# Will this change to a Trainium2 kernel pass its check?

The kernel runs 3 model parts in a row (pe, gru, lumina) on the 8 cores of one Trainium2 chip. It is written with Tile and Bass and kept as a source tree under src/, which a build step joins into one file. The check builds it, runs it in the instruction-level simulator with the race detector on, and compares the outputs with a reference. The source before the change passes.

## The change

~~~diff
--- a/src/lumina/plan.py
+++ b/src/lumina/plan.py
@@ -64,7 +64,7 @@
     ("l_y", V0 + 29696, (P, 12, 32), BF, "l_down", "end"),
     ("l_yn", V0 + 30464, (32, 1536), BF, "l_down", "end"),
 )
-AFTER_TRUNK = ("l_recv", "l_h2all", "l_PT", "l_lnr", "l_rl", "l_m2", "l_send", "l_x2", "l_x2b", "l_c", "l_sq2", "l_rstd", "l_h2", "l_hid", "l_sg", "l_c2", "l_y", "l_yn", "g_yT")
+AFTER_TRUNK = ("l_h2all", "l_x2", "l_x2b", "l_c", "l_sq2", "l_rstd", "l_h2", "l_hid", "l_sg", "l_c2", "l_y", "l_yn", "g_yT")
 def trunk_use(rows):
     return [row[0] for row in rows if row[0] not in AFTER_TRUNK]
 HEADS_USE = ("k_mats", "k_minus", "pe_y0", "g_hT", "g_w_o", "g_b_o", "g_yT", "l_qa", "l_ka", "l_va", "l_m2", "l_PT", "l_lnr", "l_rl", "l_mix", "l_w_o", "l_send", "l_recv")
--- a/src/schedule.py
+++ b/src/schedule.py
@@ -44,8 +44,7 @@
         turns, v = project.run(k, folded, angles.mark, ones, lambda: marks.extend(mlp.last_rows(k, y, banks.of("rows0_last"))))
         y0_last.send(k, 0, 128, sb.pe_y0n[:, 0, 896:1024], (k.act, marks[0]))
         y0_last.send(k, 128, 32, sb.pe_y0n[0:32, 1, 896:1024], (k.act, marks[1]))
-    early = gru.Early(k, g)
-    with passage(k, "heads", plan.HEADS_USE):
+        early = gru.Early(k, g)
         lumina.weigh_heads(k, turns, v, early)
     def send_early():
         mark = early.rows()
~~~

## Review

The change moves gru.Early and lumina.weigh_heads into the preceding passage in src/schedule.py and drops six names from AFTER_TRUNK in src/lumina/plan.py. The question is which passage encloses the moved lines and what runs before and after it.

~~~text
$ cat -n src/schedule.py | sed -n '1,80p'
1	from concourse import mybir
2	from src.common import banks, tables
3	from src.common.results import Rows
4	from src.common.sections import passage
5	from src.common.warm import warm
6	from src.gru import layer as gru
7	from src.gru.output import rows as rows_of
8	from src.lumina import enter, fold, plan, project
9	from src.lumina import layer as lumina
10	from src.lumina import mlp as mlp_of_lumina
11	from src.pe import layer as pe
12	from src.pe import mlp
13	def run(k):
14	    with k.tc.manual_schedule(engines={mybir.EngineType.SP}):
15	        stages(k)
16	def stages(k):
17	    sb = k.sb
18	    y0, y0_last, y1 = Rows(k, "y0", 160, 896), Rows(k, "y0_last", 160, 128), Rows(k, "y1", 96, 768)
19	    y2 = [Rows(k, "y2a", 32, 768), Rows(k, "y2b", 32, 768)]
20	    with passage(k, "trunk", plan.trunk_use(sb.rows), (), (y0, y0_last, y1)):
21	        y, last_product, entry, angles = pe.run(k)
22	        angles.spread(k)
23	        ones, folded, y0_rows = enter.blank(k), fold.Fold(k), mlp.RowsOf(k, y, banks.of("rows0"))
24	        g, late = gru.run(k, entry, lambda: lumina.prefetch_late(k), folded, angles.make)
25	        x, free = enter.norm_and_send(k, g, late, lambda: y0_rows.turn(range(3)))
26	        folded.scale()
27	        folded.weights()
28	        last = rows_of(k, sb.l_xT[:, 0:6], (k.dve, x), banks.of("rows1_late"), sb.g_y1[:, 1], k.act)
29	        y0_rows.turn(range(3, 7))
30	        wide, narrow = y0_rows.copy(slice(0, 896))
31	        for line, mark in free:
32	            k.pe.after(line, mark)
33	        project.seed(k, folded, (0,))
34	        k.pe.after(k.act, last)
35	        mlp.output_chunk(k, y, 7, *last_product())
36	        k.pe.after(k.act, narrow)
37	        project.seed(k, folded, (1,))
38	        enter.blank_rows(k)
39	        k.x.arrived(k.pool, "nall")
40	        y0.send(k, 0, 128, sb.pe_y0n[:, 0, 0:896], (k.act, wide))
41	        y0.send(k, 128, 32, sb.pe_y0n[0:32, 1, 0:896], (k.act, narrow))
42	        y1.send(k, 64, 32, sb.g_y1[0:32, 1], (k.act, last))
43	        marks = []
44	        turns, v = project.run(k, folded, angles.mark, ones, lambda: marks.extend(mlp.last_rows(k, y, banks.of("rows0_last"))))
45	        y0_last.send(k, 0, 128, sb.pe_y0n[:, 0, 896:1024], (k.act, marks[0]))
46	        y0_last.send(k, 128, 32, sb.pe_y0n[0:32, 1, 896:1024], (k.act, marks[1]))
47	    early = gru.Early(k, g)
48	    with passage(k, "heads", plan.HEADS_USE):
49	        lumina.weigh_heads(k, turns, v, early)
50	    def send_early():
51	        mark = early.rows()
52	        warm(k, banks.of("warm_wo2"), 7)
53	        k.x.arrived(k.pool, "att1")
54	        y1.send(k, 0, 64, sb.g_y1[0:64, 0], mark)
55	    with passage(k, "middle", plan.MIDDLE_USE, (y0, y0_last, y1)):
56	        x2 = lumina.middle(k, x, send_early)
57	        for out in (y0, y0_last, y1):
58	            out.arrived(k, k.sp)
59	        k.x.arrived(k.sp, "h2b")
60	        warm(k, banks.of("warm_wo2"), 12)
61	        tables.use(k, tables.SILU)
62	    y0.store(k, k.outs[0], 10, slice(0, 896))
63	    y0_last.store(k, k.outs[0], 10, slice(896, 1024))
64	    y1.store(k, k.outs[1], 6)
65	    with passage(k, "tail", plan.TAIL_USE, y2[:1], y2[1:]):
66	        mlp_of_lumina.run(k, x2, lambda part, rows, ready: y2[part].send(k, 0, 32, rows, ready))
67	        k.x.departed(k.pool, k.x.sent)
68	        y2[0].arrived(k, k.sp)
69	    y2[0].store(k, k.outs[2], 2, slice(0, 768))
70	    with passage(k, "last", (), y2[1:]):
71	        y2[1].arrived(k, k.sp)
72	    y2[1].store(k, k.outs[2], 2, slice(768, 1536), (k.nc.sync, k.nc.scalar))
~~~

Line 48 of src/schedule.py, before the change, opens the passage named heads behind trunk; the change drops it and its body joins trunk. The question is what a passage in src/common/sections.py does at its entry and exit.

~~~text
$ cat -n src/common/sections.py | sed -n '1,80p'
1	from contextlib import contextmanager
2	@contextmanager
3	def passage(k, name, uses, rows=(), sends=()):
4	    lines = (k.pe, k.act, k.dve, k.pool) if uses else ()
5	    done = {(r.got, 1): [r.buf[:, :, :]] for r in rows}
6	    if uses:
7	        fin = k.tc.alloc_semaphore(f"fin_{name}")
8	        done[fin, len(lines)] = [*k.sb.whole(uses), *(r.buf[:, :, :] for r in sends)]
9	    with k.tc.tile_critical(name=name, done=done):
10	        yield
11	        for line in lines:
12	            line.after(line, line.n)
13	            line.e.nop().then_inc(fin, 1)
~~~

src/common/sections.py lines 4 to 13 show four engines each waiting on themselves and incrementing a fin semaphore to 4, with done naming the listed tiles. src/schedule.py line 9 imports src/lumina/layer.py, and line 49 calls its weigh_heads. The question is what it calls, and in which order.

~~~text
$ cat -n src/lumina/layer.py | sed -n '1,80p'
1	from src.lumina import attention, enter, load, output
2	def prefetch_early(k):
3	    for key, out, in_ in load.output_weights(k):
4	        k.stream.push(key, out, in_, [(k.pe, k.up_done[7])])
5	def prefetch_late(k):
6	    for key, pieces in load.mlp_weights(k):
7	        k.stream.pieces(key, pieces, [(k.pe, k.down_done)], 3)
8	class Angles:
9	    def __init__(self, k):
10	        self.batch, self.mark = enter.load_angles(k), None
11	    def spread(self, k):
12	        self.turn = enter.spread_angles(k, self.batch)
13	    def make(self):
14	        self.mark = self.turn()
15	def weigh_heads(k, turns, v, early):
16	    mixed = attention.run(k, turns, v, early.seed, early.make)
17	    early.keep()
18	    output.partials(k, mixed)
19	def middle(k, x, idle):
20	    return output.finish(k, x, idle)
~~~

The done map of src/common/sections.py lines 5 to 9 is handed to tile_critical, and AFTER_TRUNK keeps g_yT excluded from trunk. The question is what docs say on done and tile_critical.

~~~text
$ grep -rnE 'done=|tile_critical' docs
(library or docs, not printed)
~~~

The question is what exactly happens with left-out tensors.

~~~text
$ cat -n docs/trainium-docs/programming-models/02-tile.md | sed -n '116,172p'
(library or docs, not printed)
~~~

02-tile.md line 160 answers: a left-out hand-placed tensor such as g_yT keeps the drains with a warning and its access waits for earlier work; line 118 says bodies get no internal waits. src/lumina/layer.py line 16 delegates to attention.run. The question is which tiles, banks and waits attention uses.

~~~text
$ cat -n src/lumina/attention.py | sed -n '1,80p'
1	from src.common import banks, softmax
2	from src.common.names import ACT, AXIS, P
3	from src.lumina.config import HEADS, SCALE, TILES, TOKENS
4	BANKS_MAX, BANKS_ROW, BANKS_SCORE, BANKS_OUT = (banks.of(n) for n in ("l_max", "l_row", "l_score", "l_out"))
5	def run(k, turns, v, beside, idle):
6	    nc, sb = k.nc, k.sb
7	    maxima, rows, probs, done = {}, {}, {}, {}
8	    turns[2].hold(k.pe)
9	    k.pe.after(k.act, v)
10	    for h in range(HEADS):
11	        ps = sb.bank(BANKS_MAX[h])
12	        for t in range(TILES):
13	            inst = nc.tensor.matmul(ps[:, t * TOKENS : (t + 1) * TOKENS], lhsT=sb.l_qa[:, h, t * P : (t + 1) * P], rhs=sb.l_ka[:, h], start=True, stop=True)
14	        k.dve.after(k.pe, k.pe.mark(inst))
15	        maxima[h] = k.dve.mark(nc.vector.reduce_max(out=sb.l_m2[:, 2 * h : 2 * h + 2], in_=ps.rearrange("p (t n) -> p t n", t=TILES), axis=AXIS.X))
16	    ring = softmax.Pass(BANKS_ROW)
17	    for h in range(HEADS):
18	        copier = (k.act, k.act, k.dve)[h]
19	        rows[h] = copier, softmax.max_rows(k, sb.l_m2[:, 2 * h : 2 * h + 2], maxima[h], TILES, ring, sb.l_qa[64:65, h], copier)
20	    for h in range(HEADS):
21	        ps = sb.bank(BANKS_SCORE[h])
22	        k.pe.after(*rows[h])
23	        for t in range(TILES):
24	            inst = nc.tensor.matmul(ps[:, t * TOKENS : (t + 1) * TOKENS], lhsT=sb.l_ka[:, h, t * P : (t + 1) * P], rhs=sb.l_qa[:, h], start=True, stop=True)
25	        k.act.after(k.pe, k.pe.mark(inst))
26	        probs[h] = k.act.mark(nc.scalar.activation(out=sb.l_PT[:, h].rearrange("p t n -> p (t n)"), in_=ps, func=ACT.Exp, scale=SCALE))
27	    for h in range(HEADS):
28	        k.pe.after(k.dve, maxima[h])
29	        beside(h)
30	        for t in range(TILES):
31	            done[h] = softmax.value_unit(k, sb.bank(BANKS_OUT[h])[:, 0:TOKENS], sb.l_va[:, t, h], sb.l_PT[:, h, t], probs[h], t == 0, t == TILES - 1)
32	    idle()
33	    mixed = {}
34	    for group in ((0, 1), (2,)):
35	        slot = group[0] // 2
36	        for h in group:
37	            mine, sums = softmax.halves(h == 1)
38	            k.act.after(k.pe, done[h])
39	            inst = softmax.log(k, sb.l_lnr[mine, slot], sb.bank(BANKS_OUT[h])[sums, 0:TOKENS])
40	        k.act.chain(inst)
41	        rows = slice(0, 64 * len(group))
42	        k.dve.after(k.act, k.act.mark(softmax.inverse(k, sb.l_rl[rows, slot], sb.l_lnr[rows, slot])))
43	        for h in group:
44	            mine = softmax.halves(h == 1)[0]
45	            k.dve.after(k.pe, done[h])
46	            mixed[h] = k.dve.mark(nc.vector.tensor_mul(sb.l_mix[mine, h // 2], sb.bank(BANKS_OUT[h])[mine, 0:TOKENS], sb.l_rl[mine, slot]))
47	    return mixed
~~~

src/lumina/layer.py line 18 delegates to output.partials after early.keep. The question is which tiles, sends and waits partials and finish use.

~~~text
$ cat -n src/lumina/output.py | sed -n '1,80p'
1	from src.common import banks, consts, norm
2	from src.common.names import P
3	from src.common.warm import warm
4	from src.lumina import mod, reduce
5	from src.lumina.config import EPS, GATE_A, KC, OWN, PARTS, SHIFT_M, TOKENS, WIDTH
6	BANKS, BANKS_SUM, BANKS_NORM, BANK_SPARE = (banks.of(n) for n in ("part", "sum", "l_norm", "warm_wo2"))
7	def partials(k, mixed):
8	    nc, sb = k.nc, k.sb
9	    spreads, banks_of = [], lambda m: sb.bank(BANKS[m % 4])[:, 0:TOKENS]
10	    for i in range(2):
11	        k.stream.wait(k.pe, f"l_w_o{i}")
12	    def product(m, chunk):
13	        if m >= 4 and chunk == 0:
14	            k.pe.after(*spreads[m - 4])
15	        for h in ((0, 1), (2,))[chunk]:
16	            k.pe.after(k.dve, mixed[h])
17	        w = sb.l_w_o[:, chunk, m * P : (m + 1) * P]
18	        return nc.tensor.matmul(banks_of(m), lhsT=w, rhs=sb.l_mix[:, chunk], start=chunk == 0, stop=chunk == 1)
19	    for m in range(4):
20	        product(m, 0)
21	    for m in range(KC):
22	        if m >= 4:
23	            product(m, 0)
24	        mark = k.pe.mark(product(m, 1))
25	        spreads.append(reduce.spread(k, m, banks_of(m), mark))
26	        reduce.send(k, "att", spreads, "nall")
27	def finish(k, x_mark, idle):
28	    nc, sb = k.nc, k.sb
29	    idle()
30	    k.dve.after(k.dve, x_mark)
31	    for part, chunks in enumerate(PARTS):
32	        x2 = sb.l_x2[:, chunks]
33	        reduce.gated(k, "att", part, BANKS_SUM[part], GATE_A, x2)
34	        k.dve.mark(nc.vector.tensor_add(sb.l_x2b[:, chunks], x2, sb.l_xT[:, chunks]))
35	        x2_mark = k.dve.mark(nc.vector.tensor_add(x2, x2, sb.l_xT[:, chunks]))
36	    def gather(part, mark):
37	        chunks = PARTS[part]
38	        k.pool.after(k.dve, mark)
39	        k.x.gather(f"h2{'ab'[part]}", sb.l_h2all[:, :, chunks].rearrange("p r c t -> p r (c t)"), sb.l_h2[:, chunks].rearrange("p c t -> p (c t)"), (k.pool, "att1"))
40	    steps = norm.short_norm(
41	        k, x2_mark, sb.l_x2[:, :, :], sb.l_x2b[:, :, :], (k.dve, x2_mark - 1), sb.l_c[:, :, :], sb.l_sq2[:, :, :], sb.l_rstd[:, 1], sb.l_rstd[:, 0], KC, OWN, WIDTH,
42	        consts.eps(k, EPS), BANKS_NORM, sb.l_h2[:, :, :], sb.l_g2[:, :], mod.vector(k, SHIFT_M, 0, KC), PARTS, gather,
43	    )
44	    for count in (4, 8):
45	        next(steps)
46	        warm(k, BANK_SPARE, count)
47	    norm.finish(steps)
48	    return x2_mark
~~~

Hazards: PSUM banks shared across the vanished edge, and drain waits that may cycle. The question is which banks meet.

~~~text
$ cat -n src/common/banks.py | sed -n '1,80p'
1	from src.common.stages import STAGES
2	ROWS = (
3	    ("tile", (0, 1), "start", "qkv", ()),
4	    ("q", (2,), "start", "qkv", ()),
5	    ("k", (3,), "start", "qkv", ()),
6	    ("pair", (4, 5), "start", "qkv", ()),
7	    ("v", (6,), "start", "qkv", ()),
8	    ("spare", (7,), "start", "qkv", ()),
9	    ("max", (0, 1, 2), "att", "att", ()),
10	    ("max_first", (1, 2, 3, 4), "att", "att", ("max",)),
11	    ("score", (3, 4, 5), "att", "att", ("max_first",)),
12	    ("out", (6, 7), "att", "att", ()),
13	    ("own", (1, 2), "att", "att", ("max", "max_first")),
14	    ("mod", (0,), "att", "att", ("max",)),
15	    ("wo", (0, 1, 2, 3), "wo", "wo", ()),
16	    ("norm_b", (0, 1), "wo", "wo", ("wo",)),
17	    ("wo_b", (6,), "wo", "wo", ()),
18	    ("norm", (4, 5), "wo", "wo", ()),
19	    ("warm_wo", (3,), "wo", "wo", ("wo",)),
20	    ("up", (0, 1, 2, 3, 6, 7, 4, 5), "up", "up", ()),
21	    ("down", (0, 1, 2, 3), "down", "down", ()),
22	    ("rows0", (4, 7), "gru_out", "gru_out", ()),
23	    ("gate_rx", (0, 1), "gru", "gru", ()),
24	    ("gate_z", (2, 3), "gru", "gru", ()),
25	    ("gate_h", (4,), "gru", "gru", ()),
26	    ("state", (5, 6), "down", "gru", ()),
27	    ("warm_gru", (7,), "gru", "gru", ()),
28	    ("shift", (7, 3), "gru", "gru", ("gate_z", "warm_gru")),
29	    ("angles", (1,), "gru", "gru", ("gate_rx",)),
30	    ("late", (1, 3), "gru", "gru_out", ("gate_rx", "gate_z", "shift", "angles")),
31	    ("norm_x", (0, 2), "gru_out", "l_in", ()),
32	    ("rows1_late", (5,), "gru_out", "l_in", ()),
33	    ("down_last", (5,), "l_in", "l_in", ("rows1_late",)),
34	    ("warm_in", (3,), "l_in", "l_in", ()),
35	    ("pack", (0, 1, 2), "l_qkv", "l_qkv", ()),
36	    ("mean", (3, 4), "l_qkv", "l_qkv", ()),
37	    ("rows0_last", (5,), "l_qkv", "l_qkv", ()),
38	    ("l_v", (6, 7), "l_qkv", "l_qkv", ()),
39	    ("l_score", (0, 1, 2), "l_att", "l_att", ()),
40	    ("l_max", (3, 4, 5), "l_att", "l_att", ()),
41	    ("l_out", (3, 4, 5), "l_att", "l_att", ("l_max",)),
42	    ("l_row", (6, 7), "l_att", "l_att", ()),
43	    ("warm_att", (7,), "l_att", "l_att", ("l_row",)),
44	    ("early", (7,), "l_att", "l_att", ("l_row", "warm_att")),
45	    ("part", (0, 1, 2, 6), "l_wo", "l_wo", ()),
46	    ("sum", (7, 0), "l_wo", "l_wo", ("part",)),
47	    ("rows1_early", (2,), "l_wo", "l_wo", ("part",)),
48	    ("l_norm", (3, 4), "l_wo", "l_wo", ()),
49	    ("warm_wo2", (5,), "l_wo", "l_wo", ()),
50	    ("gate", (0, 2), "l_ff", "l_ff", ()),
51	    ("gated", (1, 6), "l_ff", "l_ff", ()),
52	    ("part2", (3, 4, 5, 7), "l_down", "l_down", ()),
53	    ("sum2", (0, 6), "l_down", "l_down", ()),
54	    ("rows2", (1, 2), "l_down", "l_down", ()),
55	)
56	def checked(rows):
57	    stage, table = STAGES.index, {}
58	    for i, (name, banks, first, last, _) in enumerate(rows):
59	        for other, others, a, b, _ in rows[:i]:
60	            meet = stage(first) <= stage(b) and stage(a) <= stage(last) and set(banks) & set(others)
61	            assert not meet or other in rows[i][4], (other, name)
62	        table[name] = banks
63	    return table
64	TABLE = checked(ROWS)
65	def of(name):
66	    banks = TABLE[name]
67	    return banks[0] if len(banks) == 1 else banks
~~~

src/lumina/attention.py lines 8 and 9 wait for turns[2] and the v mark before the first bank write. The question is which banks project.run uses last and what turns and v cover.

~~~text
$ cat -n src/lumina/project.py | sed -n '1,80p'
1	from src.common import banks, consts, norm, rope, vectors
2	from src.common.names import ACT, ALU, P
3	from src.lumina.config import EPS, TOKENS, XC
4	BANKS, BANKS_MEAN, BANKS_V = banks.of("pack"), banks.of("mean"), banks.of("l_v")
5	def packs(k):
6	    sb, low, high = k.sb, slice(0, 64), slice(64, 128)
7	    return (
8	        ("lumina_gq", [(low, sb.l_qa[0:64, 0], k.act), (high, sb.l_qa[0:64, 1], k.dve)]),
9	        ("lumina_gk", [(low, sb.l_ka[0:64, 0], k.act), (high, sb.l_ka[0:64, 1], k.dve)]),
10	        ("lumina_gqk", [(low, sb.l_qa[0:64, 2], k.act), (high, sb.l_ka[0:64, 2], k.dve)]),
11	    )
12	def seed(k, fold, tiles):
13	    for i in range(3) if 0 in tiles else ():
14	        fold.seed(k.sb.bank(BANKS[i])[:, 0:TOKENS], i * P, P, True)
15	    for t in tiles:
16	        fold.seed(k.sb.bank(BANKS_V[t])[:, 0:192], 384, 192, False)
17	def product(k, i, fold):
18	    nc, sb = k.nc, k.sb
19	    ps = sb.bank(BANKS[i])[:, 0:TOKENS]
20	    for c in range(XC):
21	        k.pe.after(k.dve, fold.folded[0, c])
22	        inst = nc.tensor.matmul(ps, lhsT=sb.l_w_qkv[:, c, i * P : (i + 1) * P], rhs=sb.l_nall[:, :, c], start=False, stop=(c == XC - 1), skip_group_check=True)
23	    raw = k.pe.mark(inst)
24	    k.act.after(k.pe, raw)
25	    return raw, k.act.mark(nc.scalar.activation(out=sb.l_sq[:, i], in_=ps, func=ACT.Square))
26	def head_norm(k, i, raw, square, gain):
27	    nc, sb = k.nc, k.sb
28	    ms = sb.bank(BANKS_MEAN[i % 2])[:, 0:TOKENS]
29	    k.pe.after(k.act, square)
30	    mean = k.pe.mark(nc.tensor.matmul(ms, lhsT=sb.k_head[:, :], rhs=sb.l_sq[:, i], start=True, stop=True))
31	    m = norm.root(k, BANKS_MEAN[i % 2], TOKENS, mean, 1, consts.eps(k, EPS), sb.l_ln[:, i], sb.l_rs[:, i])
32	    k.dve.after(k.pe, raw)
33	    k.dve.after(k.act, m)
34	    return k.dve.mark(nc.vector.scalar_tensor_tensor(out=sb.l_qg[:, i], in0=sb.bank(BANKS[i])[:, 0:TOKENS], scalar=vectors.col(k, gain), in1=sb.l_rs[:, i], op0=ALU.mult, op1=ALU.mult))
35	def values(k, fold, t):
36	    nc, sb = k.nc, k.sb
37	    ps = sb.bank(BANKS_V[t])[:, 0:192]
38	    for c in range(XC):
39	        k.pe.after(k.dve, fold.folded[1, c])
40	        for i in range(4):
41	            rows = ps[32 * i : 32 * i + 32]
42	            inst = nc.tensor.matmul(rows, lhsT=sb.l_nall[:, 4 * t + i, c], rhs=sb.l_w_qkv[:, c, 384:576], start=False, stop=(c == XC - 1), skip_group_check=True)
43	    k.act.after(k.pe, k.pe.mark(inst))
44	    for head in range(3):
45	        at = 64 * (head % 2)
46	        inst = nc.scalar.copy(sb.l_va[:, t, head, at : at + 64], ps[:, 64 * head : 64 * head + 64])
47	    return k.act.mark(inst)
48	def turn(k, i, mark):
49	    return rope.add(k, mark, BANKS[i], TOKENS, k.sb.l_t1[:, i], k.sb.l_t2[:, i], packs(k)[i][1])
50	def angled(k, i, normed):
51	    sb = k.sb
52	    return rope.products(k, sb.l_qg[:, i], (k.dve, normed), sb.l_cosT[:, :], sb.l_sinT[:, :], sb.l_t1[:, i], sb.l_t2[:, i], None)
53	def run(k, fold, tables, ones, beside):
54	    gains = [gain for gain, _ in packs(k)]
55	    k.dve.after(k.act, tables)
56	    k.act.after(k.pool, ones)
57	    k.x.arrived(k.pe, "nall")
58	    raws, squares, marks, turns = {}, {}, {}, {}
59	    for i in range(2):
60	        raws[i], squares[i] = product(k, i, fold)
61	    marks[0] = angled(k, 0, head_norm(k, 0, raws[0], squares[0], gains[0]))
62	    raws[2], squares[2] = product(k, 2, fold)
63	    marks[1] = angled(k, 1, head_norm(k, 1, raws[1], squares[1], gains[1]))
64	    values(k, fold, 0)
65	    marks[2] = angled(k, 2, head_norm(k, 2, raws[2], squares[2], gains[2]))
66	    turns[0] = turn(k, 0, marks[0])
67	    v = values(k, fold, 1)
68	    beside()
69	    for i in (1, 2):
70	        turns[i] = turn(k, i, marks[i])
71	    return turns, v
~~~

In src/common/banks.py l_max reuses 3, 4, 5 of mean and rows0_last, l_score reuses pack and l_row reuses l_v; the v mark in src/lumina/project.py line 67 precedes last_rows, so bank 5 rests on turns[2]. src/lumina/project.py line 49 returns rope.add for turns[2], and attention line 8 holds the PE on it. The question is whether that hold covers an ACT mark made after last_rows.

~~~text
$ cat -n src/common/rope.py | sed -n '1,60p'
1	from src.common.names import P
2	class Tables:
3	    def __init__(self, wide, bank):
4	        self.wide, self.bank, self.turned, self.copied = wide, bank, 0, 0
5	    def spread(self, k, jobs, parts=range(4)):
6	        nc, copies = k.nc, [(i, h) for i in range(len(jobs)) for h in range(2)]
7	        k.pool.after(k.pe, self.turned)
8	        for i, h in (copies[part] for part in parts):
9	            angles = jobs[i][0]
10	            n = angles.shape[1]
11	            src = angles.unsqueeze(3).broadcast_to([P, n, 32, 2])
12	            spread = k.pool.mark(nc.gpsimd.tensor_copy(self.wide[:, 4 * i : 4 * i + n, h], src))
13	        return lambda: self.turn(k, jobs, spread)
14	    def turn(self, k, jobs, spread):
15	        nc, sb = k.nc, k.sb
16	        k.pe.after(k.pool, spread)
17	        k.pe.after(k.act, self.copied)
18	        ps = sb.bank_bf(self.bank)
19	        for i, (angles, _) in enumerate(jobs):
20	            for t in range(angles.shape[1]):
21	                src = self.wide[:, 4 * i + t].rearrange("p h i two -> p (h i two)")
22	                inst = nc.tensor.transpose(ps[:, (4 * i + t) * P : (4 * i + t + 1) * P], src, sb.k_ident[:, :])
23	        self.turned = k.pe.mark(inst)
24	        k.act.after(k.pe, self.turned)
25	        for i, (angles, out) in enumerate(jobs):
26	            cols = ps[:, 4 * i * P : (4 * i + angles.shape[1]) * P]
27	            self.copied = k.act.mark(nc.scalar.copy(out, cols.rearrange("p (t c b) -> p t c b", c=8, b=16)))
28	        return self.copied
29	class Turn:
30	    def __init__(self, raw, turned, read):
31	        self.raw, self.turned, self.read = raw, turned, read
32	    def hold(self, line):
33	        for pair in self.read:
34	            line.after(*pair)
35	def products(k, raw, raw_mark, cos, sin, t1, t2, free):
36	    k.dve.after(*raw_mark)
37	    k.dve.after(k.pe, free)
38	    k.nc.vector.tensor_mul(t1, raw, cos)
39	    return k.dve.mark(k.nc.vector.tensor_mul(t2, raw, sin))
40	def add(k, mark, bank, n, t1, t2, outs):
41	    nc, sb = k.nc, k.sb
42	    ps = sb.bank(bank)[:, 0:n]
43	    k.pe.after(k.dve, mark)
44	    nc.tensor.matmul(ps, lhsT=sb.k_ident[:, :], rhs=t1, start=True, stop=False)
45	    turned = k.pe.mark(nc.tensor.matmul(ps, lhsT=sb.k_turn[:, :], rhs=t2, start=False, stop=True))
46	    read = []
47	    for rows, dst, line in outs:
48	        line.after(k.pe, turned)
49	        read.append((line, line.mark((nc.scalar.copy if line is k.act else nc.vector.tensor_copy)(dst, ps[rows]))))
50	    return Turn(mark, turned, read)
~~~

Rope line 49 marks all turn readers, so hold covers bank 5. The new hazard: l_qa, l_ka, l_mix blanks from enter.blank and blank_rows. src/schedule.py lines 23 and 38 call enter.blank and enter.blank_rows, and src/lumina/project.py line 56 lets ACT wait for the first mark alone. The question is what these two functions write, on which engine, and with which mark.

~~~text
$ cat -n src/lumina/enter.py | sed -n '1,75p'
1	from src.common import banks, consts, norm, rope
2	from src.common.lines import Batch
3	from src.common.names import ACT, ALU, P
4	from src.lumina import load
5	from src.lumina.config import EPS, GRU_WIDTH, OWN, XC
6	BANK_ANGLES, BANKS_NORM = banks.of("angles"), banks.of("norm_x")
7	def norm_and_send(k, g, late, idle):
8	    nc, sb = k.nc, k.sb
9	    parts, n = [], OWN
10	    for i in range(2):
11	        chunks = slice(3 * i, 3 * i + 3)
12	        k.dve.after(k.pe, late.add(g, i))
13	        x = k.dve.mark(nc.vector.tensor_copy(sb.l_xT[:, chunks], late.banks[i]))
14	        parts += [(sb.l_xT[:, c], k.dve, x) for c in range(3 * i, 3 * i + 3)]
15	    row = lambda ap: ap.unsqueeze(1).broadcast_to([P, XC, n])
16	    k.dve.after(k.pe, norm.sums(k, parts, BANKS_NORM[0], n))
17	    k.dve.after(k.dve, x)
18	    idle()
19	    mean = row(sb.bank(BANKS_NORM[0])[:, 0:n])
20	    centred = k.dve.mark(nc.vector.scalar_tensor_tensor(out=sb.l_cx[:, :, :], in0=mean, scalar=-1.0 / GRU_WIDTH, in1=sb.l_xT[:, 0:XC], op0=ALU.mult, op1=ALU.add))
21	    k.act.after(k.dve, centred)
22	    squared = k.act.mark(nc.scalar.activation(out=sb.l_sqx[:, :, :], in_=sb.l_cx[:, :, :], func=ACT.Square))
23	    total = norm.sums(k, [(sb.l_sqx[:, c], k.act, squared) for c in range(XC)], BANKS_NORM[1], n)
24	    root = norm.root(k, BANKS_NORM[1], n, total, GRU_WIDTH, consts.eps(k, EPS), sb.l_rx[:, 1], sb.l_rx[:, 0])
25	    k.dve.after(k.act, root)
26	    k.dve.after(k.dve, centred)
27	    normed = k.dve.mark(nc.vector.tensor_mul(sb.l_nT[:, :, :], sb.l_cx[:, :, :], row(sb.l_rx[:, 0])))
28	    k.pool.after(k.dve, normed)
29	    k.pool.after(k.pool, k.pool.n)
30	    k.pool.after(k.dve, x)
31	    k.pool.mark(nc.gpsimd.tensor_copy(sb.l_xT[:, XC:], sb.l_xT[:, 0:XC]))
32	    k.x.gather("nall", sb.l_nall[:, :, :, :].rearrange("p r c t -> p r (c t)"), sb.l_nT[:, :, :].rearrange("p c t -> p (c t)"), (k.pool, "mod"))
33	    return x, ((k.act, root), (k.dve, normed))
34	def load_angles(k):
35	    batch = Batch(k.tc, "l_angles")
36	    load.angles(k, batch)
37	    return batch
38	def spread_angles(k, batch):
39	    sb = k.sb
40	    batch.done(k.pool)
41	    k.pool.after(k.pe, k.down_done)
42	    angles = rope.Tables(sb.l_angx, BANK_ANGLES)
43	    return angles.spread(k, [(sb.l_angn[:, i], out[:, :].rearrange("p (c s b) -> p s c b", s=2, b=16)) for i, out in enumerate((sb.l_cosT, sb.l_sinT))])
44	def blank_rows(k):
45	    k.pool.after(k.pool, k.pool.n)
46	    k.pool.mark(k.nc.gpsimd.memset(k.sb.l_mix[64:128, 1], 0.0))
47	def blank(k):
48	    nc, sb = k.nc, k.sb
49	    k.pool.after(k.pe, k.down_done)
50	    k.pool.after(k.pool, k.pool.n)
51	    nc.gpsimd.memset(sb.l_qa[64:128, :, :], 0.0)
52	    k.pool.chain(nc.gpsimd.memset(sb.l_ka[64:128, :, :], 1.0))
53	    k.pool.chain(nc.gpsimd.memset(sb.l_va[:, :, :, :], 1.0))
54	    return k.pool.mark(nc.gpsimd.memset(sb.l_w_o[64:128, 1], 0.0))
~~~

src/lumina/enter.py line 46 shows a Pool memset of l_mix[64:128, 1] whose mark is dropped, and line 32 issues nall before it. src/lumina/output.py line 18 reads l_mix[:, 1] on PE. The question is whether any wait on Pool's count follows it.

~~~text
$ grep -rnE 'k\.pool\b|line_pool|\.pool\.|\bones\b' src
src/pe/first.py:10:    k.pool.after(k.pool, k.pool.n)
src/pe/first.py:11:    return k.pool.chain(k.nc.gpsimd.memset(part, value))
src/pe/first.py:45:        self.loads.angles.done(self.k.pool)
src/pe/first.py:137:        k.pe.after(k.pool, k.cols)
src/pe/norm.py:19:    k.pool.after(k.dve, s.stats[t])
src/pe/norm.py:20:    k.pool.chain(nc.gpsimd.tensor_scalar_add(rs, sb.v_mv[:, slot, 1:2], EPS))
src/pe/norm.py:21:    s.roots[t] = k.pool.mark(consts.inverse_root(k, rs, 1))
src/pe/norm.py:24:    k.dve.after(k.pool, s.roots[t])
src/pe/output.py:21:            k.dve.after(k.pool, k.cols)
src/pe/layer.py:35:    silu = mod.condition(k, (k.pool, k.cols))
src/pe/layer.py:41:        k.pool.after(k.dve, projected.turns[2, 0].raw)
src/pe/layer.py:42:        k.sp.after(k.pool, k.pool.mark(nc.gpsimd.memset(sb.pe_xo[:, 1], 0.0)))
src/pe/attention.py:81:        k.pool.after(k.dve, s.divided[job])
src/pe/attention.py:86:    k.pe.after(k.pool, p.blank)
src/gru/layer.py:13:        k.pool.after(line, mark)
src/gru/state.py:28:    k.act.after(k.pool, blank)
src/gru/state.py:29:    k.dve.after(k.pool, blank)
src/gru/state.py:32:    return k.pool.chain(k.nc.gpsimd.memset(k.sb.g_hT[:, :, :, :], 0.0))
src/schedule.py:23:        ones, folded, y0_rows = enter.blank(k), fold.Fold(k), mlp.RowsOf(k, y, banks.of("rows0"))
src/schedule.py:39:        k.x.arrived(k.pool, "nall")
src/schedule.py:44:        turns, v = project.run(k, folded, angles.mark, ones, lambda: marks.extend(mlp.last_rows(k, y, banks.of("rows0_last"))))
src/schedule.py:53:        k.x.arrived(k.pool, "att1")
src/schedule.py:67:        k.x.departed(k.pool, k.x.sent)
src/common/sections.py:4:    lines = (k.pe, k.act, k.dve, k.pool) if uses else ()
src/common/results.py:10:            k.pool.after(line, mark)
src/common/consts.py:17:    return np.concatenate([ident, turn, head, np.ones((P, P))], axis=1).astype(ml_dtypes.bfloat16)
src/common/consts.py:30:    k.pool.chain(inst)
src/common/rope.py:7:        k.pool.after(k.pe, self.turned)
src/common/rope.py:12:            spread = k.pool.mark(nc.gpsimd.tensor_copy(self.wide[:, 4 * i : 4 * i + n, h], src))
src/common/rope.py:16:        k.pe.after(k.pool, spread)
src/common/vectors.py:55:    k.pool.after(k.act, k.act.mark(nc.scalar.copy(sb.v_cols[:, 0:n], ps)))
src/common/vectors.py:57:    return k.pool.chain(nc.gpsimd.tensor_mul(sb.v_bdls[:, :], col(k, "pe_b_down", 0, 8), col(k, "pe_ls_m", 0, 8)))
src/lumina/reduce.py:16:                k.pool.after(line, mark)
src/lumina/reduce.py:18:            k.x.scatter(f"{key}{i}", dst, k.sb.l_send[:, :, chunks].rearrange("p s m t -> p s (m t)"), (k.pool, behind))
src/lumina/output.py:38:        k.pool.after(k.dve, mark)
src/lumina/output.py:39:        k.x.gather(f"h2{'ab'[part]}", sb.l_h2all[:, :, chunks].rearrange("p r c t -> p r (c t)"), sb.l_h2[:, chunks].rearrange("p c t -> p (c t)"), (k.pool, "att1"))
src/lumina/project.py:53:def run(k, fold, tables, ones, beside):
src/lumina/project.py:56:    k.act.after(k.pool, ones)
src/lumina/mod.py:12:    k.pool.after(*cols)
src/lumina/mod.py:13:    k.pool.after(k.act, k.act.mark(nc.scalar.activation(out=sb.l_th[:, :], in_=cond, func=ACT.Tanh, scale=0.5)))
(59 lines in all)
~~~

The grep stopped at 40 of 59 lines, so it gives no complete list; the printed lines show no wait on Pool's count from a point after src/lumina/enter.py line 46. src/gru/output.py and the stream waits stay unread. The question is whether PE's read of l_mix[64:128, 1] races with the Pool memset.

## Verdict

1. The change puts weigh_heads in trunk's body. At the old edge its accesses to the tiles listed for trunk waited for fin_trunk at 4 (src/common/sections.py lines 8 to 13), which includes Pool; between two instructions of one body Tile puts no wait.
2. PSUM: the PE holds on turns[2] (src/lumina/attention.py line 8); rope.py line 49 marks ACT and DVE after last_rows, which covers banks 0 to 5. The v mark covers 6 and 7. Closed.
3. g_yT stays in AFTER_TRUNK, so done leaves it out; the Tile page says drains stay, with a warning. A slower exit is likely, a cycle unlikely; not fully closed.
4. l_qa, l_ka, l_va, l_w_o blanks: ACT waits for ones (project.py line 56), PE for later ACT marks. Closed.
5. l_mix: blank_rows (enter.py lines 44 to 46) drops its Pool mark. It comes after ones and after the nall gather of line 32. PE reads l_mix[:, 1] at output.py line 18, and the waits for that operand at line 16 are on DVE marks. In the lines read, nothing orders memset and read now. This weighs most: a data race. The unread stream waits and gru/output.py likely add no Pool wait.

Forecast: data race.

## The check

~~~text
tile_stack_pe_gru_lumina.py: 47 modules, 2189 lines
E   concourse.bass_interp.WorkerRaceCondition: Worker process crashed during simulation: 1 (exit code 1), 2 (exit code 1), 3 (exit code 1), 4 (exit code 1), 5 (exit code 1), 6 (exit code 1), 7 (exit code 1), 8 (exit code 1)
E   Worker 1 raised bass_rust.RaceCondition: Single-core race (core 0)
E   READ(timed_kernel/l_mix_223) without proper synchronization with prior op WRITE(timed_kernel/l_mix_223) which is Pool instruction #85, but this READ is only synchronized with Pool instructions through #83.
E   Prior Instruction I-3758 :  PL Memset wait:S[line_pool]>=57 out=[dt.bfloat16@timed_kernel/l_mix_223_set+33024:[[512, 64], [1, 256]]] mode=Const constant=0  update:S[line_pool]++1 layer=timed_kernel
E   Current Instruction I-4055 :  PE Matmult wait:S[line_dve]>=213 out=[dt.float32@psum_banks_set:[[4096, 128], [1, 256]]] in=[dt.bfloat16@timed_kernel/l_mix_223_set+256:[[512, 128], [1, 256]], dt.bfloat16@timed_kernel/l_w_o_178_set+1536:[[3072, 128], [1, 128]]] start_tensor_calc=False stop_tensor_calc=True tile_size=(128, 128) tile_position=(0, 0)  update:S[line_pe]++1 layer=timed_kernel
E   Prior WRITE AP: PhysicalAccessPattern(ap=[[512, 64], [1, 256]], offset=33024, dtype=dt.bfloat16, dynamic_ap_info=None, memref='timed_kernel/l_mix_223', memsetref='timed_kernel/l_mix_223_set', shape_register=None, bass_ap=None)
E   Current READ AP: PhysicalAccessPattern(ap=[[512, 128], [1, 256]], offset=256, dtype=dt.bfloat16, dynamic_ap_info=None, memref='timed_kernel/l_mix_223', memsetref='timed_kernel/l_mix_223_set', shape_register=None, bass_ap=None)
E   Shadow view of prior WRITE:2053
E   Shadow view of current READ:2319
E   Prior Instruction Traceback:
E     File "test_sim_stack_pe_gru_lumina.py", line 1161, in test_tile_stack_pe_gru_lumina
E       _rtest()
E     File "test_sim_stack_pe_gru_lumina.py", line 867, in test_tile_stack_pe_gru_lumina
E       _ret = tile_stack_pe_gru_lumina_kernel(tc, ins, outs)
E     File "src/main.py:36, in tile_stack_pe_gru_lumina_kernel
E       schedule__run(k)
E     File "src/schedule.py:15, in schedule__run
E       schedule__stages(k)
E     File "src/schedule.py:38, in schedule__stages
E       lumina_enter__blank_rows(k)
E     File "src/lumina/enter.py:46, in lumina_enter__blank_rows
E       k.pool.mark(k.nc.gpsimd.memset(k.sb.l_mix[64:128, 1], 0.0))
E   Current Instruction Traceback:
E     File "test_sim_stack_pe_gru_lumina.py", line 1161, in test_tile_stack_pe_gru_lumina
E       _rtest()
E     File "test_sim_stack_pe_gru_lumina.py", line 867, in test_tile_stack_pe_gru_lumina
E       _ret = tile_stack_pe_gru_lumina_kernel(tc, ins, outs)
E     File "src/main.py:36, in tile_stack_pe_gru_lumina_kernel
E       schedule__run(k)
E     File "src/schedule.py:15, in schedule__run
E       schedule__stages(k)
E     File "src/schedule.py:48, in schedule__stages
E       lumina_layer__weigh_heads(k, turns, v, early)
E     File "src/lumina/layer.py:18, in lumina_layer__weigh_heads
E       lumina_output__partials(k, mixed)
E     File "src/lumina/output.py:24, in lumina_output__partials
E       mark = k.pe.mark(product(m, 1))
E     File "src/lumina/output.py:18, in product
E       return nc.tensor.matmul(banks_of(m), lhsT=w, rhs=sb.l_mix[:, chunk], start=chunk == 0, stop=chunk == 1)
E   caused by RuntimeError: in instruction I-4055: OpDebugInfo(OpDebugInfoData { op_name: None, tensorizer_id: None, filename: Some("tile_stack_pe_gru_lumina.py"), lineno: Some(1265), bass_funcname: Some("lumina_output__partials.<locals>.product"), kernel_name: Some("test_tile_stack_pe_gru_lumina:timed_kernel"), 
E   (The other workers' errors are in this exception's `raised`, and on stderr.)
1 failed
~~~

## Finding the cause

The message answers: PE instruction I-4055 reads l_mix against Pool memset I-3758, number 85, while PE knows Pool through number 83. The question is whether check.log also prints a warning on drains or on g_yT for the trunk section.

~~~text
$ grep -rnE '[Ww]arn|drain|g_yT|left out|leaves out|done=' check.log
1:WARNING: tile_critical section (traced at src/common/sections.py:9) still waits and drains, because done= leaves out timed_kernel/g_yT_176
591:WARNING  concourse:_compat.py:1116 tile_critical section (traced at src/common/sections.py:9) still waits and drains, because done= leaves out timed_kernel/g_yT_176
~~~

The unread seeds and adds of Early could hold accesses with a missing order of the same kind. The question is which waits and tiles src/gru/output.py shows.

~~~text
$ grep -rnE . src/gru/output.py
1:from src.common.names import P
2:from src.gru.config import FIRST_BLOCK, KC, SEQ
3:PAIR = 2 * SEQ
4:class Output:
5:    def __init__(self, k, first, pairs, banks):
6:        self.k, self.first, self.pairs, self.n, self.each = k, first, pairs, PAIR * pairs, KC // len(banks)
7:        self.banks = [k.sb.bank(bank)[:, 0 : self.each * self.n].rearrange("p (m t) -> p m t", t=self.n) for bank in banks]
8:    def seed(self, parts=(0, 1)):
9:        k, sb, x0 = self.k, self.k.sb, SEQ * FIRST_BLOCK + PAIR * self.first
10:        chunk = [self.banks[m // self.each][:, m % self.each] for m in range(KC)]
11:        for m in range(KC) if 0 in parts else ():
12:            rhs = sb.pe_y0[:, m, x0 : x0 + self.n]
13:            k.nc.tensor.matmul(chunk[m], lhsT=sb.k_ident[:, :], rhs=rhs, start=m % self.each == 0, stop=False, skip_group_check=True)
14:        for m in range(KC) if 1 in parts else ():
15:            lhs = sb.g_b_o[:, m * P : (m + 1) * P]
16:            k.nc.tensor.matmul(chunk[m], lhsT=lhs, rhs=sb.k_ones[0:1, 0 : self.n], start=False, stop=False, skip_group_check=True)
17:        for i in range(8):
18:            k.stream.wait(k.pe, f"g_w_o{i}")
19:    def add(self, g, i):
20:        k, sb = self.k, self.k.sb
21:        last = 2 * (self.first + self.pairs)
22:        for chunks, line, marks in ((range(4), k.act, g.heads), (range(4, KC), k.dve, g.tails)):
23:            k.pe.after(line, marks[last])
24:            for m in range(self.each):
25:                at = (self.each * i + m) * P
26:                for c in chunks:
27:                    lhs = sb.g_w_o[:, c, at : at + P]
28:                    inst = self.product(i, m, lhs, c)
29:        return k.pe.mark(inst)
30:    def product(self, i, m, lhs, c):
31:        at = 64 * self.first + 48
32:        rhs = self.k.sb.g_hT[:, c].rearrange("p s b -> p (s b)")[:, at : at + 64 * self.pairs - 32]
33:        if self.pairs == 2:
34:            rhs = self.k.sb.g_hT[:, c, 1:5].rearrange("p (i s) b -> p i (s b)", i=2)[:, :, 16:48]
35:        return self.k.nc.tensor.matmul(self.banks[i][:, m], lhsT=lhs, rhs=rhs, start=False, stop=c == KC - 1, skip_group_check=True)
36:def rows(k, x, mark, bank, out, line):
37:    n = x.shape[2]
38:    ps = k.sb.bank_bf(bank)[0:n, 0 : KC * P]
39:    k.pe.after(*mark)
40:    for m in range(KC):
(43 lines in all)
~~~

check.log answers that trunk still waits and drains because done leaves out g_yT; src/gru/output.py lines 18 and 23 wait on streams, ACT and DVE, none on Pool in the 40 lines printed. The question is whether a PE wait on the l_mix memset, with g_yT listed, passes.

The race detector names PE matmul I-4055 (src/lumina/output.py line 18) reading l_mix with Pool known through instruction 83, while the memset of l_mix[64:128, 1] at src/lumina/enter.py line 46 is number 85. blank_rows drops its mark, and project.py line 56 waits for the earlier ones mark. Formerly the read lay in the heads section, behind fin_trunk for the tiles listed for trunk, and Pool raises fin_trunk too. The change moved weigh_heads into trunk's body at src/schedule.py line 48, and between two instructions of one body Tile puts no wait; the wait printed with the read is line_dve at 213. A second effect is in check.log line 1: trunk still waits and drains, because done leaves out g_yT. The patch lets the PE wait for the memset's mark and lists g_yT.

~~~diff
--- a/src/lumina/enter.py
+++ b/src/lumina/enter.py
@@ -43,7 +43,7 @@
     return angles.spread(k, [(sb.l_angn[:, i], out[:, :].rearrange("p (c s b) -> p s c b", s=2, b=16)) for i, out in enumerate((sb.l_cosT, sb.l_sinT))])
 def blank_rows(k):
     k.pool.after(k.pool, k.pool.n)
-    k.pool.mark(k.nc.gpsimd.memset(k.sb.l_mix[64:128, 1], 0.0))
+    return k.pool.mark(k.nc.gpsimd.memset(k.sb.l_mix[64:128, 1], 0.0))
 def blank(k):
     nc, sb = k.nc, k.sb
     k.pool.after(k.pe, k.down_done)
--- a/src/lumina/plan.py
+++ b/src/lumina/plan.py
@@ -64,7 +64,7 @@
     ("l_y", V0 + 29696, (P, 12, 32), BF, "l_down", "end"),
     ("l_yn", V0 + 30464, (32, 1536), BF, "l_down", "end"),
 )
-AFTER_TRUNK = ("l_h2all", "l_x2", "l_x2b", "l_c", "l_sq2", "l_rstd", "l_h2", "l_hid", "l_sg", "l_c2", "l_y", "l_yn", "g_yT")
+AFTER_TRUNK = ("l_h2all", "l_x2", "l_x2b", "l_c", "l_sq2", "l_rstd", "l_h2", "l_hid", "l_sg", "l_c2", "l_y", "l_yn")
 def trunk_use(rows):
     return [row[0] for row in rows if row[0] not in AFTER_TRUNK]
 HEADS_USE = ("k_mats", "k_minus", "pe_y0", "g_hT", "g_w_o", "g_b_o", "g_yT", "l_qa", "l_ka", "l_va", "l_m2", "l_PT", "l_lnr", "l_rl", "l_mix", "l_w_o", "l_send", "l_recv")
--- a/src/schedule.py
+++ b/src/schedule.py
@@ -35,7 +35,7 @@
         mlp.output_chunk(k, y, 7, *last_product())
         k.pe.after(k.act, narrow)
         project.seed(k, folded, (1,))
-        enter.blank_rows(k)
+        blanked = enter.blank_rows(k)
         k.x.arrived(k.pool, "nall")
         y0.send(k, 0, 128, sb.pe_y0n[:, 0, 0:896], (k.act, wide))
         y0.send(k, 128, 32, sb.pe_y0n[0:32, 1, 0:896], (k.act, narrow))
@@ -45,6 +45,7 @@
         y0_last.send(k, 0, 128, sb.pe_y0n[:, 0, 896:1024], (k.act, marks[0]))
         y0_last.send(k, 128, 32, sb.pe_y0n[0:32, 1, 896:1024], (k.act, marks[1]))
         early = gru.Early(k, g)
+        k.pe.after(k.pool, blanked)
         lumina.weigh_heads(k, turns, v, early)
     def send_early():
         mark = early.rows()
~~~

The check likely passes: the PE then knows Pool through the l_mix memset before its first product, and the warning about waits and drains for g_yT likely disappears. The remaining risk is another access at the former edge whose missing wait the first race hid.

~~~text
tile_stack_pe_gru_lumina.py: 47 modules, 2190 lines
Relative error of output 0 in the simulator: 2.944e-03
Relative error of output 1 in the simulator: 4.073e-03
Relative error of output 2 in the simulator: 4.555e-03
1 passed
~~~

The fix was run again with one part left out at a time (lines of the changed kernel):
- src/lumina/enter.py:46: needed; without it: E   concourse.bass_interp.WorkerRaceCondition: Worker process crashed during simulation: 1 (exit code 1), 2 (exit code 1), 3 (exit code 1), 4 (exit code 1), 5 (exit code 1), 6 (exit code 1), 7 (exit c
- src/lumina/plan.py:67: not needed, the check passes without it.
- src/schedule.py:38: needed; without it: E   NameError: name 'blanked' is not defined
- src/schedule.py:48: needed; without it: E   concourse.bass_interp.WorkerRaceCondition: Worker process crashed during simulation: 1 (exit code 1), 2 (exit code 1), 3 (exit code 1), 4 (exit code 1), 5 (exit code 1), 6 (exit code 1), 7 (exit c

What is left of the fix, which passes:

~~~diff
--- a/src/lumina/enter.py
+++ b/src/lumina/enter.py
@@ -43,7 +43,7 @@
     return angles.spread(k, [(sb.l_angn[:, i], out[:, :].rearrange("p (c s b) -> p s c b", s=2, b=16)) for i, out in enumerate((sb.l_cosT, sb.l_sinT))])
 def blank_rows(k):
     k.pool.after(k.pool, k.pool.n)
-    k.pool.mark(k.nc.gpsimd.memset(k.sb.l_mix[64:128, 1], 0.0))
+    return k.pool.mark(k.nc.gpsimd.memset(k.sb.l_mix[64:128, 1], 0.0))
 def blank(k):
     nc, sb = k.nc, k.sb
     k.pool.after(k.pe, k.down_done)
--- a/src/schedule.py
+++ b/src/schedule.py
@@ -35,7 +35,7 @@
         mlp.output_chunk(k, y, 7, *last_product())
         k.pe.after(k.act, narrow)
         project.seed(k, folded, (1,))
-        enter.blank_rows(k)
+        blanked = enter.blank_rows(k)
         k.x.arrived(k.pool, "nall")
         y0.send(k, 0, 128, sb.pe_y0n[:, 0, 0:896], (k.act, wide))
         y0.send(k, 128, 32, sb.pe_y0n[0:32, 1, 0:896], (k.act, narrow))
@@ -45,6 +45,7 @@
         y0_last.send(k, 0, 128, sb.pe_y0n[:, 0, 896:1024], (k.act, marks[0]))
         y0_last.send(k, 128, 32, sb.pe_y0n[0:32, 1, 896:1024], (k.act, marks[1]))
         early = gru.Early(k, g)
+        k.pe.after(k.pool, blanked)
         lumina.weigh_heads(k, turns, v, early)
     def send_early():
         mark = early.rows()
~~~

## Why

The Pool memset of l_mix[64:128, 1] in blank_rows (src/lumina/enter.py line 46) and the PE matmul that reads l_mix (src/lumina/output.py line 18) used to lie in two sections, trunk and heads. AFTER_TRUNK does not name l_mix, so trunk listed it under fin_trunk at 4, and Pool gave one of those increments after waiting for its own marks. The change moved the matmul into trunk's body too, where its printed wait was on line_dve. RaceCondition named this pair: Pool instruction 85 against a read synchronized through 83. With a PE wait on the memset's mark the check passed; without that line it ended in WorkerRaceCondition again, the printed text breaking off before any tile.

In these runs the read raced inside the memset's section without that wait, and held across the section edge or behind it.

Read before the verdict: src/schedule.py:1-80, src/common/sections.py:1-80, src/lumina/layer.py:1-80, docs/trainium-docs/programming-models/02-tile.md:116-172, src/lumina/attention.py:1-80, src/lumina/output.py:1-80, src/common/banks.py:1-80, src/lumina/project.py:1-80, src/common/rope.py:1-60, src/lumina/enter.py:1-75.
